# Will this change to a Trainium2 kernel pass its check?

The kernel runs 3 model parts in a row (electra, cnx2, lstm) on the 8 cores of one Trainium2 chip. It is written with Tile and Bass and kept as a source tree under src/, which a build step joins into one file. The check builds it, runs it in the instruction-level simulator with the race detector on, and compares the outputs with a reference. The source before the change passes.

## The change

~~~diff
--- a/src/cnx2/conv.py
+++ b/src/cnx2/conv.py
@@ -34,9 +34,9 @@
     norms.stats(k, rows, OWN, EPS, st, mv)
     norms.apply_halves(k, [n[:, :HALF], n[:, HALF:]], rows, OWN, mv)
     norms.turned(k, (2, 3), n, 4, OWN, COLS[b].cols(k, "g"), COLS[b].cols(k, "b"), hT)
-def run(k, b, port):
+def run(k, b):
     banks = conv(k, b)
     spin(k, 4, 8)
     norm(k, b, banks)
-    port.gather(k.sb(f"c{b}_hT")[:], "R p t c -> S p R t c")
+    k.x.gather(f"hTa{b}", k.sb(f"c{b}_hT")[:], "R p t c -> S p R t c")
 
--- a/src/cnx2/down.py
+++ b/src/cnx2/down.py
@@ -4,7 +4,7 @@
 from src.cnx2.config import CT, FM, HALO, OWN, T
 from src.cnx2.plan import COLS
 LEAD = 3
-def run(k, b, port, loads):
+def run(k, b, loads):
     ys, z = k.sb(f"c{b}_ys"), k.sb(f"c{b}_z")
     loads(k.stream.gate(behind=z[:, 0, :1]))
     banks = [k.ps(t, [P, T], F32, "down") for t in range(CT)]
@@ -21,7 +21,7 @@
             halos(k, s, ys)
         s.finished("pe", z, k.sb(f"c{b}_wdown"), k.sb(f"c{b}_sums"), k.sb("ones_f"))
         s.finished("dve", *banks, total, ys, k.sb(f"c{b}_plain"), k.sb(f"c{b}_grn"), k.sb(f"c{b}_li"), COLS[b].tile(k))
-    port.scatter(ys[:].rearrange("p s t c -> p s (t c)"), "R p S c -> S p R c")
+    k.x.scatter(f"yr{b}", ys[:].rearrange("p s t c -> p s (t c)"), "R p S c -> S p R c")
 def mean(k, b, s, total):
     nc, g, li, sums = k.nc, k.sb(f"c{b}_grn"), k.sb(f"c{b}_li"), k.sb(f"c{b}_sums")
     small, v = g[:, 3, :], nc.vector
--- a/src/cnx2/plan.py
+++ b/src/cnx2/plan.py
@@ -20,7 +20,7 @@
         Span(c + "res", (P, CT, cols), F32, "e_out" if b == 0 else "c0_sum", c + "sum"),
         Span(c + "n", (OWN, D), BF16, c + "conv", c + "conv"),
         Span(c + "hT", (P, CT, OWN), BF16, c + "conv", c + "up"),
-        Span(c + "hTa", (P, CORES, CT, OWN), BF16, "e_ffn" if b == 0 else "c0_down", c + "up"),
+        Span(c + "hTa", (P, CORES, CT, OWN), BF16, "begin", c + "up"),
         Span(c + "hid", (P, FM, T), BF16, c + "up", c + "down"),
         Span(c + "sq", (P, T), BF16, c + "up", c + "up"),
         Span(c + "z", (P, FM, T), BF16, c + "up", c + "down"),
@@ -28,9 +28,9 @@
         Span(c + "li", (P, CT), F32, c + "down", c + "down"),
         Span(c + "grn", (P, 4, FM), F32, c + "up", c + "down"),
         Span(c + "sum1", (1, 1), F32, c + "up", c + "down"),
-        Span(c + "sums", (1, CORES, 1), F32, c + "conv", c + "down"),
+        Span(c + "sums", (1, CORES, 1), F32, "begin", c + "down"),
         Span(c + "ys", (P, CORES, CT, cols), BF16, c + "conv", c + "sum"),
-        Span(c + "yr", (P, CORES, CT * cols), BF16, c + "conv", c + "sum"),
+        Span(c + "yr", (P, CORES, CT * cols), BF16, "begin", c + "sum"),
         Span(c + "st", (OWN, 2, 6), F32, c + "conv", c + "conv"),
         Span(c + "mv", (OWN, 4), F32, c + "conv", c + "conv"),
         *COLS[b].spans,
--- a/src/cnx2/up.py
+++ b/src/cnx2/up.py
@@ -3,8 +3,8 @@
 from src.common.types import ACT, ALU, CORES, F32, P
 from src.cnx2.config import CT, EPS, FF, FM, T
 from src.cnx2.plan import COLS
-def run(k, b, port, loads):
-    nc, h, hid = k.nc, k.sb(f"c{b}_hTa"), k.sb(f"c{b}_hid")
+def run(k, b, loads):
+    h, hid = k.sb(f"c{b}_hTa"), k.sb(f"c{b}_hid")
     loads(k.stream.gate(behind=h[:, 0, 0, :1]))
     wide = [k.ps(3 + m, [P, T], F32, "up") for m in range(FM)]
     plain = [k.ps((0, 1, 2, 7)[t], [P, T], F32, "plain") for t in range(4)]
@@ -22,7 +22,7 @@
         s.finished("dve", hid, k.sb(f"c{b}_z"), k.sb(f"c{b}_sq"), k.sb(f"c{b}_grn"))
         s.finished("pool", k.sb("half"))
         s.finished("one", total, k.sb(f"c{b}_sum1"))
-    port.gather(k.sb(f"c{b}_sum1")[:], "R o c -> S o R c")
+    k.x.gather(f"sums{b}", k.sb(f"c{b}_sum1")[:], "R o c -> S o R c")
 def widen(k, b, s, m, ps):
     nc, w, h, hid, g, sq = k.nc, *(k.sb(f"c{b}_{x}") for x in ("wup", "hTa", "hid", "grn", "sq"))
     last = group(k, ps[:, :], [(w[:, t, m * P : (m + 1) * P], h[:, :, t, :]) for t in range(CT)])
--- a/src/common/exchange.py
+++ b/src/common/exchange.py
@@ -3,44 +3,38 @@
 from concourse.replica_groups import get_cc_xor_peer_info
 from src.common.types import CORES, GROUP
 ARMS = 256
-class Port:
-    def __init__(self, c, dst):
-        self.c, self.dst = c, dst
-    def gather(self, src, pattern, **sizes):
-        self._send(src, repeat=pattern, sizes=sizes or None)
-    def scatter(self, src, pattern, **sizes):
-        self._send(src, rearrange=pattern, sizes=sizes or None)
-    def _send(self, src, **word):
-        inc = self.c.remote_dma_broadcast_einops(self.dst, src, remote_sem=self.c.sems[0], **word)
-        self.c.wait_inc(self.c.sems[0], inc, acquire=[self.dst])
-class Exchange:
-    def __init__(self, k):
-        self.k = k
-    @contextmanager
-    def open(self, dst, stream=None):
-        with self.k.tc.collective(replica_groups=GROUP, shared_outs=[dst], sems=1, stream=stream) as c:
-            yield Port(c, dst)
-    @contextmanager
-    def open_rank0(self, slots, stream="out", behind=None):
-        wholes, tc = [whole for whole, _ in slots], self.k.tc
+class Entry:
+    def __init__(self, k, c, buffers):
+        self.k, self.c = k, c
+        self.at = {name: (dst, sem) for (name, dst), sem in zip(buffers.items(), c.sems)}
+    def gather(self, name, src, pattern, **sizes):
+        self._send(name, src, repeat=pattern, sizes=sizes or None)
+    def scatter(self, name, src, pattern, **sizes):
+        self._send(name, src, rearrange=pattern, sizes=sizes or None)
+    def _send(self, name, src, **word):
+        dst, sem = self.at[name]
+        inc = self.c.remote_dma_broadcast_einops(dst, src, remote_sem=sem, **word)
+        self.c.wait_inc(sem, inc, acquire=[dst])
+    def to_rank0(self, name, slot, src, behind=None):
+        (dst, sem), pool = self.at[name], self.k.nc.gpsimd
         if behind is not None:
-            self.k.nc.gpsimd.tensor_copy(self.k.sb("scrap")[:1, :1], behind)
-        with tc.collective(replica_groups=GROUP, shared_outs=wholes, sems=1, stream=stream) as c:
-            def send(sources):
-                for arm in tc.SwitchCoreId([mybir.EngineType.Pool], n=ARMS):
-                    rank = arm.logical % CORES
-                    if rank:
-                        to = peer(arm, rank)
-                        for (_, slot), src in zip(slots, sources):
-                            c.remote_dma(
-                                slot(rank), src, remote_sem=c.sems[0],
-                                pid=to.peer_pid, routing_id=to.peer_routing_id, dma_engine_mask=to.peer_dma_mask,
-                            )
-                    else:
-                        c.wait_entry_barrier(synchronizes=wholes)
-                        queues = sum(peer(arm, r, sender=r).peer_dma_mask.bit_count() for r in range(1, CORES))
-                        c.wait_inc(c.sems[0], queues * len(slots), acquire=wholes)
-            yield send
+            pool.tensor_copy(self.k.sb("scrap")[:1, :1], behind)
+        for arm in self.k.tc.SwitchCoreId([mybir.EngineType.Pool], n=ARMS):
+            rank = arm.logical % CORES
+            if rank:
+                to = peer(arm, rank)
+                self.c.remote_dma(
+                    slot(rank), src, remote_sem=sem,
+                    pid=to.peer_pid, routing_id=to.peer_routing_id, dma_engine_mask=to.peer_dma_mask,
+                )
+            else:
+                queues = sum(peer(arm, r, sender=r).peer_dma_mask.bit_count() for r in range(1, CORES))
+                self.c.wait_inc(sem, queues, acquire=[dst])
 def peer(arm, xor, sender=0):
     return get_cc_xor_peer_info(arm.logical ^ sender, xor, node_id_4=arm.node_id_4)
+@contextmanager
+def entry(k, buffers):
+    with k.tc.collective(replica_groups=GROUP, shared_outs=list(buffers.values()), sems=len(buffers)) as c:
+        k.x = Entry(k, c, buffers)
+        yield
 
--- a/src/common/kernel.py
+++ b/src/common/kernel.py
@@ -1,12 +1,11 @@
 from src.common.arena import Arena
-from src.common.exchange import Exchange
 from src.common.stream import Stream
 class Kernel:
     def __init__(self, tc, ins, outs, stack, spans):
         self.tc, self.nc, self.ins, self.outs = tc, tc.nc, ins, outs
         self.arena = Arena(tc, stack, spans)
         self.stream = Stream(self)
-        self.exchange = Exchange(self)
+        self.x = None
         self._pid, self.flags = None, {}
     @property
     def pid(self):
--- a/src/electra/output.py
+++ b/src/electra/output.py
@@ -11,8 +11,7 @@
     clear_slots(k, k.sb("e_y")[:, 1:, :])
 def send(k, behind):
     y, n = k.sb("e_y"), HEAD + HALO + OWN
-    with k.exchange.open_rank0([(y[:n], lambda r: y[:n, r, :])], behind=behind) as send:
-        send([y[:n, 0, :]])
+    k.x.to_rank0("y0", lambda r: y[:n, r, :], y[:n, 0, :], behind)
 def store(k):
     y, n, out = k.sb("e_y"), HEAD + HALO + OWN, k.outs[0]
     k.nc.sync.dma_start(out=out[:FIRST, :].rearrange("(r p) n -> p r n", p=HEAD), in_=y[:HEAD])
--- a/src/electra/plan.py
+++ b/src/electra/plan.py
@@ -19,7 +19,7 @@
     Span("e_soft", (P, NT, 4), F32, "e_attn", "e_attn"),
     Span("e_oT", (E, T + HALO), BF16, "begin", "e_attn"),
     Span("e_mix", (E, CORES, NR), BF16, "e_attn", "e_proj"),
-    Span("e_mixT", (P, KT, NR), BF16, "e_attn", "e_proj"),
+    Span("e_mixT", (P, KT, NR), BF16, "begin", "e_proj"),
     Span("e_res", (NR, D), BF16, "begin", "e_proj"),
     Span("e_wo", (P, KT, D), BF16, "begin", "e_proj"),
     Span("e_orow", (1, 2 * D), BF16, "begin", "e_ffn"),
--- a/src/electra/proj.py
+++ b/src/electra/proj.py
@@ -32,5 +32,5 @@
 def project(k, sums):
     for c in range(KT):
         sums.add(k.sb("e_mixT")[:, c, :], k.sb("e_wo")[:, c, :], stop=c == KT - 1)
-    norm_transposed(k, sums, "g_a", "b_a", k.sb("e_x1T"), (2, 3, 4), (8, 4))
+    norm_transposed(k, sums, "g_a", "b_a", k.sb("e_x1T"), (2, 3, 4), (8, 2))
 
--- a/src/lstm/mlp.py
+++ b/src/lstm/mlp.py
@@ -1,7 +1,7 @@
 from src.common.matmul import copy, group
 from src.common.types import ACT, F32, P
 from src.lstm.config import FM, H, HT, Q, ROWS
-from src.lstm.plan import COLS, of, stream
+from src.lstm.plan import COLS, of
 def up(k, c, tiles=range(FM)):
     n, hid = of(k, c, "nTa"), of(k, c, "hid")
     for m in tiles:
@@ -15,11 +15,6 @@
         ps = k.ps((7, 4, 5)[n], [P, 512], F32, "mdown")
         group(k, ps[:], [(hid[:, m, :], k.sb(f"l_wmdown{m}")[:, cols]) for m in range(FM)])
         copy(k, ys[:, cols], ps[:], act=n % 2)
-def scatter(k, c, port):
-    port.scatter(of(k, c, "ys")[:], "R (S q) n -> S (R q) n", q=Q)
-def down(k, c, port):
-    partial(k, c)
-    scatter(k, c, port)
-def open_down(k, c):
-    return k.exchange.open(of(k, c, "yr")[:], stream=stream(c))
+def scatter(k, c):
+    k.x.scatter(f"yr{c}", of(k, c, "ys")[:], "R (S q) n -> S (R q) n", q=Q)
 
--- a/src/lstm/norm.py
+++ b/src/lstm/norm.py
@@ -1,18 +1,14 @@
 from src.common import norms
 from src.common.types import BF16
 from src.lstm.config import EPS, HS, HT, Q, ZP
-from src.lstm.plan import COLS, of, stream
+from src.lstm.plan import COLS, of
 def normalize(k, c):
     zr, n, mv = of(k, c, "zr"), of(k, c, "n"), of(k, c, "mv")
     norms.finish(k, zr[:, :, ZP:], Q, EPS, mv)
     norms.apply(k, n[:].rearrange("p (r n) -> p r n", n=HS), zr[:, :, :ZP].bitcast(BF16), Q, mv)
 def turned(k, c):
     norms.turned(k, (5, 6), of(k, c, "n"), HT - 2, Q, COLS.cols(k, "g_m"), COLS.cols(k, "b_m"), of(k, c, "nT"))
-def gather(k, c, port):
-    port.gather(of(k, c, "nT")[:], "R p t c -> S p R t c")
-def turn(k, c, port):
+def turn(k, c):
     turned(k, c)
-    gather(k, c, port)
-def open_turn(k, c):
-    return k.exchange.open(of(k, c, "nTa")[:], stream=stream(c))
+    k.x.gather(f"nTa{c}", of(k, c, "nT")[:], "R p t c -> S p R t c")
 
--- a/src/lstm/output.py
+++ b/src/lstm/output.py
@@ -23,9 +23,11 @@
     close_rows(k, c, open_rows(k, c))
 def clear(k):
     clear_slots(k, k.sb("l_y")[:])
-def open_send(k, parts, stream, behind=None):
-    y = k.sb("l_y")[:, parts.start : parts.stop, :]
-    return k.exchange.open_rank0([(y, lambda r: y[r * Q : (r + 1) * Q])], stream, behind), y[:Q]
+def memory(k, parts):
+    return k.sb("l_y")[:, parts.start : parts.stop, :]
+def send(k, name, parts, behind=None):
+    y = memory(k, parts)
+    k.x.to_rank0(name, lambda r: y[r * Q : (r + 1) * Q], y[:Q], behind)
 def store(k, c):
     k.nc.sync.dma_start(out=k.outs[2][c * ROWS : (c + 1) * ROWS, :], in_=k.sb("l_y")[:, c, :])
 
--- a/src/lstm/plan.py
+++ b/src/lstm/plan.py
@@ -11,17 +11,15 @@
     l = f"l{c}_"
     return [
         Span(l + "z", (ROWS, ZW), F32, "l_recur", "l_out"),
-        Span(l + "zr", (Q, CORES, ZW), F32, "l_recur", "l_out"),
+        Span(l + "zr", (Q, CORES, ZW), F32, "l_begin", "l_out"),
         Span(l + "mv", (Q, 4), F32, "l_recur", "l_out"),
         Span(l + "n", (Q, H), BF16, "l_recur", "l_out"),
         Span(l + "nT", (P, HT, Q), BF16, "l_recur", "l_out"),
-        Span(l + "nTa", (P, CORES, HT, Q), BF16, "l_recur", "l_out"),
+        Span(l + "nTa", (P, CORES, HT, Q), BF16, "l_begin", "l_out"),
         Span(l + "hid", (P, FM, ROWS), BF16, "l_recur", "l_out"),
         Span(l + "ys", (ROWS, H), BF16, "l_recur", "l_out"),
-        Span(l + "yr", (ROWS, H), BF16, "l_recur", "l_out"),
+        Span(l + "yr", (ROWS, H), BF16, "l_begin", "l_out"),
     ]
-def stream(c):
-    return f"rows{c % SETS}"
 def of(k, c, name):
     return k.sb(f"l{c % SETS}_{name}")
 SPANS = [
@@ -37,9 +35,9 @@
     Span("l_iota", (P, CT, HS), F32, "c0_up", "c1_up"),
     Span("l_sel", (P, CT, HS), BF16, "c1_up", "l_out"),
     Span("l_c", (P, CU), F32, "l_begin", "l_recur"),
-    Span("l_xg", (P, CORES, CT, POS), BF16, "c1_down", "l_recur"),
+    Span("l_xg", (P, CORES, CT, POS), BF16, "begin", "l_recur"),
     Span("l_xT", (P, CT, T), BF16, "l_begin", "l_out"),
-    Span("l_h", (P, STEPS + 1, KR, B), BF16, "c1_sum", "l_out"),
+    Span("l_h", (P, STEPS + 1, KR, B), BF16, "l_begin", "l_out"),
     *[Span(f"l_s{i}", (P, GATES, CU), F32, "l_begin", "l_recur") for i in range(2)],
     *[Span(f"l_t{i}", (P, 3, CU), F32, "l_begin", "l_recur") for i in range(2)],
     *[Span(f"l_hb{i}", (P, CU), BF16, "l_begin", "l_recur") for i in range(2)],
@@ -53,6 +51,10 @@
     *COLS.spans,
     *[s for c in range(SETS) for s in part_spans(c)],
 ]
+def buffers(k):
+    slots = {f"h{s}": k.sb("l_h")[:, s + 1].rearrange("p (a j) b -> p a (j b)", j=CH) for s in range(STEPS)}
+    parts = {f"{name}{c}": of(k, c, name)[:] for c in range(PARTS) for name in ("zr", "nTa", "yr")}
+    return slots | parts
 def specs(all8):
     return {
         "lstm_w_o": (None, all8),
--- a/src/lstm/proj.py
+++ b/src/lstm/proj.py
@@ -1,6 +1,6 @@
 from src.common.types import BF16, F32, P
 from src.lstm.config import B, CT, HS, KR, PART, Q, ZP
-from src.lstm.plan import of, stream
+from src.lstm.plan import of
 class Sums:
     def __init__(self, k, c):
         self.k, self.c = k, c
@@ -22,8 +22,7 @@
     z = of(k, c, "z")
     k.nc.vector.bn_stats(z[:, ZP:], ps[:])
     k.nc.scalar.copy(z[:, :ZP].bitcast(BF16), ps[:])
-    with k.exchange.open(of(k, c, "zr")[:], stream=stream(c)) as port:
-        port.scatter(z[:], "R (S q) n -> S q R n", q=Q)
+    k.x.scatter(f"zr{c}", z[:], "R (S q) n -> S q R n", q=Q)
 def open_part(k, c):
     sums = Sums(k, c)
     sums.inputs()
--- a/src/lstm/recur.py
+++ b/src/lstm/recur.py
@@ -1,6 +1,6 @@
 from src.common.warm import spin
 from src.lstm.cell import update
-from src.lstm.config import B, CH, CU, STEPS
+from src.lstm.config import B, CU, STEPS
 from src.lstm.gates import Gates
 REST = 4
 AHEAD = 6
@@ -10,21 +10,19 @@
     gates.state(stop=False)
     return gates
 def run(k, now, arrived, between):
-    h, x = k.sb("l_h"), k.sb("l_xT")
+    x = k.sb("l_xT")
     for step in range(STEPS):
-        slot = h[:, step + 1].rearrange("p (a j) b -> p a (j b)", j=CH)
-        with k.exchange.open(slot, stream="state") as port:
-            now.state() if step else now.inputs(stop=True)
-            arrived(step)
-            then = None
-            if step + 1 < STEPS:
-                rows = slice((step + 1) * B, (step + 2) * B)
-                then = Gates(k, step + 1, lambda t, rows=rows: x[:, t, rows])
-            hs = update(k, step, now.ps, lambda: then and then.inputs(AHEAD))
-            port.gather(hs[:], "R (p a) c -> S (R p) a c", a=CU // 16)
-            if then:
-                then.inputs()
-            now = then
+        now.state() if step else now.inputs(stop=True)
+        arrived(step)
+        then = None
+        if step + 1 < STEPS:
+            rows = slice((step + 1) * B, (step + 2) * B)
+            then = Gates(k, step + 1, lambda t, rows=rows: x[:, t, rows])
+        hs = update(k, step, now.ps, lambda: then and then.inputs(AHEAD))
+        k.x.gather(f"h{step}", hs[:], "R (p a) c -> S (R p) a c", a=CU // 16)
+        if then:
+            then.inputs()
+        now = then
         between(step)
         spin(k, 7, REST)
 
--- a/src/lstm/tail.py
+++ b/src/lstm/tail.py
@@ -8,9 +8,6 @@
         self.sums[c] = proj.open_part(self.k, c)
     def close_proj(self, c):
         proj.close_part(self.k, c, self.sums.pop(c))
-    def turn(self, c):
-        with norm.open_turn(self.k, c) as port:
-            norm.turn(self.k, c, port)
     def arrived(self, step):
         if 0 < step <= c_output.TILES:
             c_output.store(self.k, step - 1, self.k.stream.gate())
@@ -26,7 +23,7 @@
             norm.normalize(k, 0)
             self.open_proj(1)
         elif step == 6:
-            self.turn(0)
+            norm.turn(k, 0)
         elif step == 7:
             mlp.up(k, 0, (0, 1))
         elif step == 8:
@@ -36,9 +33,8 @@
             norm.normalize(k, 1)
             mlp.partial(k, 0)
         elif step == 10:
-            with mlp.open_down(k, 0) as port:
-                mlp.scatter(k, 0, port)
-            self.turn(1)
+            mlp.scatter(k, 0)
+            norm.turn(k, 1)
             self.open_proj(2)
         elif step == 11:
             mlp.up(k, 1)
@@ -46,27 +42,20 @@
         k = self.k
         self.close_proj(2)
         mlp.partial(k, 1)
-        with mlp.open_down(k, 1) as port:
-            mlp.scatter(k, 1, port)
+        mlp.scatter(k, 1)
         output.rows(k, 0)
-        with norm.open_turn(k, 2) as port:
-            norm.normalize(k, 2)
-            norm.turn(k, 2, port)
+        norm.normalize(k, 2)
+        norm.turn(k, 2)
         output.rows(k, 1)
-        opened, src = output.open_send(k, range(2), "out0", behind=plan.of(k, 2, "nTa")[:1, 0, 0, :1])
-        with opened as send:
-            send([src])
-        with mlp.open_down(k, 2) as port:
-            mlp.up(k, 2)
-            mlp.partial(k, 2)
-            mlp.scatter(k, 2, port)
+        output.send(k, "y01", range(2), behind=plan.of(k, 2, "nTa")[:1, 0, 0, :1])
+        mlp.up(k, 2)
+        mlp.partial(k, 2)
+        mlp.scatter(k, 2)
         output.store(k, 0)
         output.store(k, 1)
         banks = output.open_rows(k, 2)
-        opened, src = output.open_send(k, range(2, 3), "out1")
-        with opened as send:
-            spin(k, 2, 8)
-            output.close_rows(k, 2, banks)
-            send([src])
+        spin(k, 2, 8)
+        output.close_rows(k, 2, banks)
+        output.send(k, "y2", range(2, 3))
         output.store(k, 2)
 
--- a/src/schedule.py
+++ b/src/schedule.py
@@ -1,6 +1,7 @@
 from concourse import mybir
 from src.cnx2 import conv, down, plan as c_plan, taps, total, up
 from src.common import consts
+from src.common.exchange import entry
 from src.common.types import ACT, ALL
 from src.common.warm import idle, spin
 from src.electra import attention, ffn, output as e_output, plan as e_plan, proj, qkv
@@ -10,6 +11,9 @@
     return {**e_plan.specs(ALL), **c_plan.specs(ALL), **l_plan.specs(ALL)}
 def spans():
     return [*consts.SPANS, *e_plan.SPANS, *c_plan.SPANS, *l_plan.SPANS]
+def buffers(k):
+    blocks = {f"{name}{b}": k.sb(f"c{b}_{name}")[:] for b in range(2) for name in ("hTa", "sums", "yr")}
+    return {"mixT": k.sb("e_mixT")[:], **blocks, "y0": k.sb("e_y")[:], "xg": k.sb("l_xg")[:]}
 def electra(k):
     e_plan.load_first(k)
     consts.build(k)
@@ -20,22 +24,20 @@
     c_plan.load_mask(k)
     attention.prepare(k)
     e_plan.load_residual(k)
-    e_output.clear(k)
     spin(k, 7, 7)
     k.stage("e_qkv")
     qkv.transpose_x(k)
     spin(k, 7, 3)
     qkv.project(k)
     k.stage("e_attn")
-    with k.exchange.open(k.sb("e_mixT")[:]) as port:
-        attention.attend(k)
-        port.scatter(k.sb("e_mix")[:], "R (p a) S c -> S (R p) a c", a=4)
+    attention.attend(k)
+    k.x.scatter("mixT", k.sb("e_mix")[:], "R (p a) S c -> S (R p) a c", a=4)
     k.nc.scalar.preload_act_table(ACT.Gelu_apprx_tanh)
     k.stage("e_proj")
     e_plan.COLS.build(k, 6)
     ps = proj.open_sums(k)
     c_plan.COLS[0].build(k, 7)
-    spin(k, 5, 12)
+    spin(k, 5, 9)
     proj.project(k, ps)
     k.stage("e_ffn")
     gate = k.stream.gate()
@@ -63,37 +65,35 @@
     ),
 }
 def block(k, b):
-    ex, loads = k.exchange.open, {name: lambda g, f=f: f[b](k, g) for name, f in LOADS.items()}
-    with ex(k.sb(f"c{b}_hTa")[:]) as port:
-        k.stage(f"c{b}_conv")
-        loads["begin"](k.stream.gate())
-        if b == 0:
-            down.prepare(k)
-        conv.run(k, b, port)
+    loads, name = {n: lambda g, f=f: f[b](k, g) for n, f in LOADS.items()}, "l_wback" if b else "l_win"
+    k.stage(f"c{b}_conv")
+    loads["begin"](k.stream.gate())
+    if b == 0:
+        down.prepare(k)
+    conv.run(k, b)
     if b == 0:
         c_plan.COLS[1].build(k, 6)
         e_output.rows(k)
         conv.residual(k)
         taps.bias(k, 1)
         taps.build(k, 1, range(4))
-    name = "l_wback" if b else "l_win"
     place.place_six(k, name, 0, 3 if b else 4)
-    idle(k, 7, 4)
-    with ex(k.sb(f"c{b}_sums")[:]) as port:
-        k.stage(f"c{b}_up")
-        up.run(k, b, port, loads["up"])
+    idle(k, 7, 5)
+    k.stage(f"c{b}_up")
+    up.run(k, b, loads["up"])
     if b:
         begin.select(k)
         e_output.store(k)
     else:
         begin.count(k)
-    with ex(k.sb(f"c{b}_yr")[:]) as port:
-        k.stage(f"c{b}_down")
-        down.run(k, b, port, loads["down"])
+    k.stage(f"c{b}_down")
+    down.run(k, b, loads["down"])
     if b == 0:
         taps.build(k, 1, range(4, 6))
     place.place_six(k, name, 6, 3 if b else 4)
     place.double(k, [f"{name}{t}" for t in range(12)])
+    if b:
+        l_output.clear(k)
     idle(k, 7, 5)
 def cnx2(k):
     block(k, 0)
@@ -101,15 +101,12 @@
     e_output.send(k, k.sb("c0_yr")[:1, 0, :1])
     total.first(k)
     block(k, 1)
-    with k.exchange.open(k.sb("l_xg")[:]) as port:
-        k.stage("c1_sum")
-        total.last(k)
-        port.gather(k.sb("c_yT")[:], "R p t c -> S p R t c")
+    k.stage("c1_sum")
+    total.last(k)
+    k.x.gather("xg", k.sb("c_yT")[:], "R p t c -> S p R t c")
 def lstm(k):
-    k.stage("l_begin")
     place.place(k, "l_bin", act=False)
     place.double(k, ["l_bin"])
-    l_output.clear(k)
     begin.first_state(k)
     l_plan.COLS.build(k, 7)
     k.stage("l_recur")
@@ -123,7 +120,11 @@
 def run(k):
     e = mybir.EngineType
     with k.tc.manual_schedule(engines={e.PE, e.Activation, e.DVE, e.Pool, e.SP}):
-        electra(k)
-        cnx2(k)
-        lstm(k)
+        e_output.clear(k)
+        with entry(k, buffers(k)):
+            electra(k)
+            cnx2(k)
+        k.stage("l_begin")
+        with entry(k, l_plan.buffers(k) | {"y01": l_output.memory(k, range(2)), "y2": l_output.memory(k, range(2, 3))}):
+            lstm(k)
 
~~~

## Review

The change replaces per-transfer collectives by two long ones, each with one semaphore per buffer. The first question is how src/schedule.py orders stages, clears and loads around the two new entries.

~~~text
$ cat -n src/schedule.py | sed -n '1,80p'
1	from concourse import mybir
2	from src.cnx2 import conv, down, plan as c_plan, taps, total, up
3	from src.common import consts
4	from src.common.types import ACT, ALL
5	from src.common.warm import idle, spin
6	from src.electra import attention, ffn, output as e_output, plan as e_plan, proj, qkv
7	from src.lstm import begin, output as l_output, place, plan as l_plan, recur
8	from src.lstm.tail import Tail
9	def specs():
10	    return {**e_plan.specs(ALL), **c_plan.specs(ALL), **l_plan.specs(ALL)}
11	def spans():
12	    return [*consts.SPANS, *e_plan.SPANS, *c_plan.SPANS, *l_plan.SPANS]
13	def electra(k):
14	    e_plan.load_first(k)
15	    consts.build(k)
16	    begin.pick(k)
17	    e_plan.load_rest(k)
18	    for b in range(2):
19	        c_plan.load_params(k, b)
20	    c_plan.load_mask(k)
21	    attention.prepare(k)
22	    e_plan.load_residual(k)
23	    e_output.clear(k)
24	    spin(k, 7, 7)
25	    k.stage("e_qkv")
26	    qkv.transpose_x(k)
27	    spin(k, 7, 3)
28	    qkv.project(k)
29	    k.stage("e_attn")
30	    with k.exchange.open(k.sb("e_mixT")[:]) as port:
31	        attention.attend(k)
32	        port.scatter(k.sb("e_mix")[:], "R (p a) S c -> S (R p) a c", a=4)
33	    k.nc.scalar.preload_act_table(ACT.Gelu_apprx_tanh)
34	    k.stage("e_proj")
35	    e_plan.COLS.build(k, 6)
36	    ps = proj.open_sums(k)
37	    c_plan.COLS[0].build(k, 7)
38	    spin(k, 5, 12)
39	    proj.project(k, ps)
40	    k.stage("e_ffn")
41	    gate = k.stream.gate()
42	    for b in range(2):
43	        c_plan.load_weights(k, b, gate)
44	    l_plan.load_input(k, gate, range(4))
45	    y = ffn.ffn(k)
46	    taps.build(k, 0)
47	    taps.bias(k, 0)
48	    k.stage("e_out")
49	    ffn.finish(k, y)
50	    conv.take(k)
51	LOADS = {
52	    "begin": (
53	        lambda k, g: l_plan.load_input(k, g, range(4, 10)),
54	        lambda k, g: [l_plan.load_state(k, g, range(10, 12)), *(l_plan.load_up(k, g, i) for i in range(4))],
55	    ),
56	    "up": (
57	        lambda k, g: [l_plan.load_offset(k, g), l_plan.load_input(k, g, range(10, 12)), l_plan.load_state(k, g, range(6))],
58	        lambda k, g: [l_plan.load_small(k, g), l_plan.load_proj(k, g), l_plan.load_down(k, g, 0)],
59	    ),
60	    "down": (
61	        lambda k, g: l_plan.load_state(k, g, range(6, 10)),
62	        lambda k, g: [l_plan.load_down(k, g, m) for m in (1, 2)],
63	    ),
64	}
65	def block(k, b):
66	    ex, loads = k.exchange.open, {name: lambda g, f=f: f[b](k, g) for name, f in LOADS.items()}
67	    with ex(k.sb(f"c{b}_hTa")[:]) as port:
68	        k.stage(f"c{b}_conv")
69	        loads["begin"](k.stream.gate())
70	        if b == 0:
71	            down.prepare(k)
72	        conv.run(k, b, port)
73	    if b == 0:
74	        c_plan.COLS[1].build(k, 6)
75	        e_output.rows(k)
76	        conv.residual(k)
77	        taps.bias(k, 1)
78	        taps.build(k, 1, range(4))
79	    name = "l_wback" if b else "l_win"
80	    place.place_six(k, name, 0, 3 if b else 4)
~~~

The schedule loads and clears within the old stages. The new design rests on the collective's entry, exit, semaphore and barrier rules. This grep asks which pages describe the collective, its entry barrier and its shared outputs.

~~~text
$ grep -rnE 'entry_barrier|shared_outs|collective\(|wait_inc' docs
(library or docs, not printed)
~~~

The docs grep pointed to docs/trainium-docs/programming-models/02-tile.md lines 87, 120, 328 and 329. Which rules does the page give on the wait at an entry?

~~~text
$ cat -n docs/trainium-docs/programming-models/02-tile.md | sed -n '80,140p'
(library or docs, not printed)
~~~

How many entries does each entry pass as sems: what are STEPS, PARTS, SETS and the other lstm constants?

~~~text
$ grep -rnE . src/lstm/config.py
1:from src.common.types import CORES, P
2:STEPS = 12
3:B = 32
4:T = STEPS * B
5:H = 1536
6:IN = 768
7:KT = 2 * IN // P
8:CT = IN // P
9:HS = H // CORES
10:KR = H // P
11:HT = H // P
12:GATES = 4
13:CH = 4
14:CU = HS // CH
15:FF = 3072
16:FS = FF // CORES
17:FM = FS // P
18:EPS = 1e-5
19:POS = 48
20:PART = 4
21:PARTS = STEPS // PART
22:ROWS = PART * B
23:Q = ROWS // CORES
24:ZP = HS // 2
25:ZW = ZP + 6
26:NW = 2 * HS
27:NN = H // NW
~~~

STEPS is 12 and PART is 4, so PARTS is 3; the second entry takes 12 h slots, 3 times 3 part slots, and y01 and y2, 23 in all. Parts index tiles modulo SETS. What is SETS, and do two parts land in one tile?

~~~text
$ cat -n src/lstm/plan.py | sed -n '1,75p'
1	import concourse.bass as bass
2	import numpy as np
3	from src.common.arena import Span
4	from src.common.params import Columns
5	from src.common.types import BF16, CORES, F32, P
6	from src.lstm.config import B, CH, CT, CU, FM, FS, GATES, H, HS, HT, IN, KR, KT, PARTS, POS, Q, ROWS, STEPS, T, ZW
7	COLS = Columns("l", dict(b_mup=FM, g_m=HT, b_m=HT), "c1_up", "l_begin", "l_out")
8	RAW = (("e_ffn", "c0_conv"), ("c0_conv", "c0_down"), ("c0_up", "c1_conv"), ("c0_down", "c1_down"))
9	SETS = 3
10	def part_spans(c):
11	    l = f"l{c}_"
12	    return [
13	        Span(l + "z", (ROWS, ZW), F32, "l_recur", "l_out"),
14	        Span(l + "zr", (Q, CORES, ZW), F32, "l_recur", "l_out"),
15	        Span(l + "mv", (Q, 4), F32, "l_recur", "l_out"),
16	        Span(l + "n", (Q, H), BF16, "l_recur", "l_out"),
17	        Span(l + "nT", (P, HT, Q), BF16, "l_recur", "l_out"),
18	        Span(l + "nTa", (P, CORES, HT, Q), BF16, "l_recur", "l_out"),
19	        Span(l + "hid", (P, FM, ROWS), BF16, "l_recur", "l_out"),
20	        Span(l + "ys", (ROWS, H), BF16, "l_recur", "l_out"),
21	        Span(l + "yr", (ROWS, H), BF16, "l_recur", "l_out"),
22	    ]
23	def stream(c):
24	    return f"rows{c % SETS}"
25	def of(k, c, name):
26	    return k.sb(f"l{c % SETS}_{name}")
27	SPANS = [
28	    *[Span(f"l_win{t}_raw", (P, GATES, HS), BF16, *RAW[t // 6]) for t in range(KT)],
29	    *[Span(f"l_wback{r}_raw", (P, GATES, HS), BF16, *RAW[2 + r // 6]) for r in range(KR)],
30	    *[Span(f"l_win{t}", (P, CH, GATES, CU), BF16, RAW[t // 6][1], "l_recur") for t in range(KT)],
31	    *[Span(f"l_wback{r}", (P, CH, GATES, CU), BF16, RAW[2 + r // 6][1], "l_recur") for r in range(KR)],
32	    Span("l_bin_raw", (1, GATES, HS), BF16, "c1_up", "l_begin"),
33	    Span("l_bin", (1, CH, GATES, CU), BF16, "l_begin", "l_recur"),
34	    Span("l_h0", (B, H), BF16, "c1_up", "l_begin"),
35	    Span("l_c0", (P, HS), BF16, "c1_up", "l_begin"),
36	    Span("l_off", (P, 1), F32, "c0_conv", "c1_up"),
37	    Span("l_iota", (P, CT, HS), F32, "c0_up", "c1_up"),
38	    Span("l_sel", (P, CT, HS), BF16, "c1_up", "l_out"),
39	    Span("l_c", (P, CU), F32, "l_begin", "l_recur"),
40	    Span("l_xg", (P, CORES, CT, POS), BF16, "c1_down", "l_recur"),
41	    Span("l_xT", (P, CT, T), BF16, "l_begin", "l_out"),
42	    Span("l_h", (P, STEPS + 1, KR, B), BF16, "c1_sum", "l_out"),
43	    *[Span(f"l_s{i}", (P, GATES, CU), F32, "l_begin", "l_recur") for i in range(2)],
44	    *[Span(f"l_t{i}", (P, 3, CU), F32, "l_begin", "l_recur") for i in range(2)],
45	    *[Span(f"l_hb{i}", (P, CU), BF16, "l_begin", "l_recur") for i in range(2)],
46	    *[Span(f"l_hs{i}", (CU, P), BF16, "l_begin", "l_recur") for i in range(2)],
47	    Span("l_wo", (P, KR, HS), BF16, "c1_up", "l_out"),
48	    Span("l_brow", (1, HS + H), BF16, "c1_up", "l_out"),
49	    *[Span(f"l_wmup{t}", (P, 3, FS), BF16, "c1_conv", "l_out") for t in range(HT // 3)],
50	    *[Span(f"l_wmdown{m}", (P, H), BF16, "c1_up", "l_out") for m in range(FM)],
51	    Span("l_pick", (ROWS, Q), BF16, "begin", "l_out"),
52	    Span("l_y", (ROWS, PARTS, H), BF16, "begin", "l_out"),
53	    *COLS.spans,
54	    *[s for c in range(SETS) for s in part_spans(c)],
55	]
56	def specs(all8):
57	    return {
58	        "lstm_w_o": (None, all8),
59	        "lstm_b_o": (all8,),
60	        "lstm_w_mup": (None, all8),
61	        "lstm_b_mup": (all8,),
62	        "lstm_w_mdown": (all8, None),
63	    }
64	def load_input(k, gate, tiles):
65	    w = k.ins["lstm_w_in"][:, :].rearrange("(t p) (g n) -> p t g n", p=P, g=GATES)
66	    for t in tiles:
67	        win = k.sb(f"l_win{t}_raw")
68	        k.stream.load(win, [(win[:], w[:, t, :, bass.ds(k.pid * HS, HS)])], gate=gate)
69	def load_state(k, gate, tiles):
70	    w = k.ins["lstm_w_back"][:, :].rearrange("(p r) (g n) -> p r g n", p=P, g=GATES)
71	    for r in tiles:
72	        wback = k.sb(f"l_wback{r}_raw")
73	        k.stream.load(wback, [(wback[:], w[:, r, :, bass.ds(k.pid * HS, HS)])], gate=gate)
74	def load_small(k, gate):
75	    i, ld, mine = k.ins, k.stream.load, bass.ds(k.pid * HS, HS)
~~~

SETS is 3, so the parts 0 to 2 have separate zr, nTa and yr tiles and no slot is reused. Hazards to close: local writes into the exposed buffers (first_state, rows, clears). e_y is open to peers from the first entry. Where is e_y declared, and which local code writes the exposed tiles mixT, hTa, sums, yr, e_y, l_xg, l_h and l_y?

~~~text
$ grep -rnE 'mixT"|hTa"|_sums"|_yr"|"e_y"|"l_xg"|"l_h"|"l_y"|"(zr|nTa|yr)"|"yr|"e_mixT|first_state|def (clear|prepare|take|residual)' src
src/electra/proj.py:34:        sums.add(k.sb("e_mixT")[:, c, :], k.sb("e_wo")[:, c, :], stop=c == KT - 1)
src/electra/output.py:9:    copy(k, k.sb("e_y")[:NR, 0, :], ps[:NR, :], act=True)
src/electra/output.py:10:def clear(k):
src/electra/output.py:11:    clear_slots(k, k.sb("e_y")[:, 1:, :])
src/electra/output.py:13:    y, n = k.sb("e_y"), HEAD + HALO + OWN
src/electra/output.py:17:    y, n, out = k.sb("e_y"), HEAD + HALO + OWN, k.outs[0]
src/electra/plan.py:22:    Span("e_mixT", (P, KT, NR), BF16, "e_attn", "e_proj"),
src/electra/plan.py:34:    Span("e_y", (NR, CORES, D), BF16, "begin", "l_recur"),
src/electra/attention.py:36:def prepare(k):
src/cnx2/down.py:22:        s.finished("pe", z, k.sb(f"c{b}_wdown"), k.sb(f"c{b}_sums"), k.sb("ones_f"))
src/cnx2/down.py:26:    nc, g, li, sums = k.nc, k.sb(f"c{b}_grn"), k.sb(f"c{b}_li"), k.sb(f"c{b}_sums")
src/cnx2/down.py:44:def prepare(k):
src/cnx2/total.py:5:    yr = k.sb(f"c{b}_yr")
src/cnx2/plan.py:23:        Span(c + "hTa", (P, CORES, CT, OWN), BF16, "e_ffn" if b == 0 else "c0_down", c + "up"),
src/cnx2/plan.py:33:        Span(c + "yr", (P, CORES, CT * cols), BF16, c + "conv", c + "sum"),
src/cnx2/conv.py:9:def take(k):
src/cnx2/conv.py:14:def residual(k):
src/cnx2/up.py:7:    nc, h, hid = k.nc, k.sb(f"c{b}_hTa"), k.sb(f"c{b}_hid")
src/cnx2/up.py:27:    nc, w, h, hid, g, sq = k.nc, *(k.sb(f"c{b}_{x}") for x in ("wup", "hTa", "hid", "grn", "sq"))
src/schedule.py:30:    with k.exchange.open(k.sb("e_mixT")[:]) as port:
src/schedule.py:67:    with ex(k.sb(f"c{b}_hTa")[:]) as port:
src/schedule.py:82:    with ex(k.sb(f"c{b}_sums")[:]) as port:
src/schedule.py:90:    with ex(k.sb(f"c{b}_yr")[:]) as port:
src/schedule.py:101:    e_output.send(k, k.sb("c0_yr")[:1, 0, :1])
src/schedule.py:104:    with k.exchange.open(k.sb("l_xg")[:]) as port:
src/schedule.py:113:    begin.first_state(k)
src/common/clear.py:1:def clear(k, slots):
src/lstm/gates.py:20:        h = self.k.sb("l_h")
src/lstm/recur.py:8:    got = k.sb("l_xg")
src/lstm/recur.py:13:    h, x = k.sb("l_h"), k.sb("l_xT")
src/lstm/proj.py:18:        h, w = self.k.sb("l_h"), self.k.sb("l_wo")
src/lstm/proj.py:25:    with k.exchange.open(of(k, c, "zr")[:], stream=stream(c)) as port:
src/lstm/norm.py:6:    zr, n, mv = of(k, c, "zr"), of(k, c, "n"), of(k, c, "mv")
src/lstm/norm.py:17:    return k.exchange.open(of(k, c, "nTa")[:], stream=stream(c))
src/lstm/output.py:7:    zr, banks = of(k, c, "zr"), []
src/lstm/output.py:17:    y, out = of(k, c, "yr"), k.sb("l_y")
src/lstm/output.py:24:def clear(k):
src/lstm/output.py:25:    clear_slots(k, k.sb("l_y")[:])
src/lstm/output.py:27:    y = k.sb("l_y")[:, parts.start : parts.stop, :]
src/lstm/output.py:30:    k.nc.sync.dma_start(out=k.outs[2][c * ROWS : (c + 1) * ROWS, :], in_=k.sb("l_y")[:, c, :])
(53 lines in all)
~~~

The list shows no local producer for mixT, hTa or xg in those lines, while e_y row slot 0 is written at src/electra/output.py line 9 and e_y was already declared from begin. What does clear_slots use, now that it runs ahead of load_first and consts.build?

~~~text
$ grep -rnE . src/common/clear.py
1:def clear(k, slots):
2:    zeros = k.sb("zeros")[: slots.shape[0], :256]
3:    flat = slots.rearrange("p r n -> p (r n)").rearrange("p (r n) -> p r n", n=zeros.shape[-1])
4:    k.nc.scalar.copy(flat, zeros.unsqueeze(1).to_broadcast(list(flat.shape)))
~~~

l_h is exposed from the second entry, which precedes first_state. What do begin.py's pick, count, select and first_state touch, and on which engines?

~~~text
$ cat -n src/lstm/begin.py | sed -n '1,75p'
1	from src.common.types import ALU, AXIS, BF16, CORES, P
2	from src.lstm.config import B, CH, CT, HS, KR, POS, Q, ROWS
3	def take_input(k):
4	    got, x = k.sb("l_xg"), k.sb("l_xT")
5	    x = x[:].rearrange("p t (r c) -> p r t c", c=POS)
6	    k.nc.vector.tensor_copy(x[:, 0], got[:, 0])
7	    for r in range(1, CORES):
8	        k.nc.gpsimd.tensor_copy(x[:, r], got[:, r])
9	def first_state(k):
10	    h0, ident = k.sb("l_h0"), k.sb("ident")
11	    ps = k.ps(6, [P, KR, B], BF16, "h0T")
12	    for r in range(KR):
13	        k.nc.tensor.transpose(ps[:, r, :], h0[:, r::KR], ident[:B, :B])
14	    k.nc.vector.tensor_copy(k.sb("l_h")[:, 0], ps[:])
15	    c0, c = k.sb("l_c0"), k.sb("l_c")
16	    for j in range(CH):
17	        s = slice(B * j, B * (j + 1))
18	        k.nc.vector.tensor_single_scalar(c[s, :], c0[s, j::CH], 0.5, ALU.mult)
19	def pick(k):
20	    rows = k.sb("ident")[:ROWS, :ROWS].rearrange("p (r q) -> p q r", q=Q)
21	    with k.nc.allow_low_precision("a sum of zeros and one 1"):
22	        k.nc.vector.tensor_reduce(k.sb("l_pick")[:], rows, AXIS.X, ALU.add)
23	def count(k):
24	    k.nc.gpsimd.iota(k.sb("l_iota")[:], [[P, CT], [-1, HS]], base=0, channel_multiplier=1, allow_small_or_imprecise_dtypes=True)
25	def select(k):
26	    k.nc.vector.tensor_single_scalar(k.sb("l_sel")[:], k.sb("l_iota")[:], k.sb("l_off")[:, 0:1], ALU.is_equal)
~~~

clear.py line 4 reads the tile zeros on the scalar engine. In the changed run, e_output.clear precedes electra, and consts.build is inside electra. Does consts.build, or code traced earlier, write zeros?

~~~text
$ grep -rnE zeros src
src/common/clear.py:2:    zeros = k.sb("zeros")[: slots.shape[0], :256]
src/common/clear.py:3:    flat = slots.rearrange("p r n -> p (r n)").rearrange("p (r n) -> p r n", n=zeros.shape[-1])
src/common/clear.py:4:    k.nc.scalar.copy(flat, zeros.unsqueeze(1).to_broadcast(list(flat.shape)))
src/common/warm.py:4:    z = k.sb("zeros")
src/common/consts.py:6:    Span("zeros", (P, 512), BF16, "begin", LAST),
src/common/consts.py:16:    v.memset(k.sb("zeros")[:], 0.0)
src/lstm/begin.py:21:    with k.nc.allow_low_precision("a sum of zeros and one 1"):
~~~

Over src, the memset at src/common/consts.py line 16 is the writer of zeros that the grep shows. Is that line in build, and what else does build do before it?

~~~text
$ cat -n src/common/consts.py | sed -n '1,40p'
1	from concourse.masks import make_identity
2	from src.common.arena import Span
3	from src.common.stages import LAST
4	from src.common.types import BF16, F32, P
5	SPANS = [
6	    Span("zeros", (P, 512), BF16, "begin", LAST),
7	    Span("ident", (P, P), BF16, "begin", LAST),
8	    Span("ones", (P, 512), BF16, "begin", LAST),
9	    Span("ones_f", (P, P), F32, "begin", LAST),
10	    Span("minus_half", (P, 1), F32, "begin", LAST),
11	    Span("half", (P, 1), F32, "begin", LAST),
12	    Span("scrap", (1, 1), BF16, "begin", LAST),
13	]
14	def build(k):
15	    v = k.nc.vector
16	    v.memset(k.sb("zeros")[:], 0.0)
17	    make_identity(k.nc, k.sb("ident")[:])
18	    v.memset(k.sb("ones")[:], 1.0)
19	    v.memset(k.sb("ones_f")[:], 1.0)
20	    v.memset(k.sb("minus_half")[:], -0.5)
21	    v.memset(k.sb("half")[:], 0.5)
~~~

The changed order seems to trace the reader of zeros before the memset. Is consts.build called from anywhere besides src/schedule.py, such as main.py, ahead of schedule.run?

~~~text
$ grep -rnE 'consts|schedule\.run|\brun\(k|TileContext\(|def build' src
src/main.py:8:        schedule.run(Kernel(tc, ins, outs, stack, schedule.spans()))
src/cnx2/down.py:7:def run(k, b, port, loads):
src/cnx2/conv.py:37:def run(k, b, port):
src/cnx2/taps.py:4:def build(k, b, tiles=range(CT)):
src/cnx2/up.py:6:def run(k, b, port, loads):
src/schedule.py:3:from src.common import consts
src/schedule.py:12:    return [*consts.SPANS, *e_plan.SPANS, *c_plan.SPANS, *l_plan.SPANS]
src/schedule.py:15:    consts.build(k)
src/schedule.py:72:        conv.run(k, b, port)
src/schedule.py:84:        up.run(k, b, port, loads["up"])
src/schedule.py:92:        down.run(k, b, port, loads["down"])
src/schedule.py:120:    recur.run(k, gates, tail.arrived, tail.between)
src/schedule.py:123:def run(k):
src/common/params.py:19:    def build(self, k, bank):
src/common/consts.py:14:def build(k):
src/lstm/recur.py:12:def run(k, now, arrived, between):
~~~

The call of consts.build is line 15 of src/schedule.py, inside electra. The call sites decide the order in the program. How does the library treat a read of a tile with no writer yet: an error at build, or NaN or an uninitialized read in the simulator?

~~~text
$ grep -rnE '[Uu]ninitiali[sz]ed|unwritten|never written|read before' lib/concourse
(library or docs, not printed)
~~~

bass_interp_rust.pyi line 462 says unwritten bytes raise by default. The zeros hazard is decided by src/common/clear.py line 4, src/common/consts.py line 16 and the order in schedule.py. Does the changed kernel stop at that read?

## Verdict

1. The change opens one collective for electra and cnx2 and one for lstm, with one semaphore per buffer. To clear e_y before the first entry signal, it moves e_output.clear(k) ahead of electra(k).
2. Before, consts.build (src/schedule.py line 15) preceded the clear (line 23). src/common/clear.py line 4 has the scalar engine copy from zeros; the memset at src/common/consts.py line 16 writes zeros, and a grep over src shows no other writer. Tile orders the copy behind a write traced earlier.
3. Now the copy is traced first, so no earlier write exists to wait for, and the memset waits behind the copy as a later overwrite. The copy reads unwritten SBUF. bass_interp_rust.pyi line 462 says such reads raise by default. This weighs most and fires.
4. Slot reuse between lstm parts is closed: SETS is 3 (src/lstm/plan.py line 9) and PARTS is 3, so each part has its own tiles.
5. first_state writes l_h slot 0 (src/lstm/begin.py line 14), while the changed buffers start at slot step + 1: closed.
6. Open: a limit on the 9 and 23 semaphores, the arena top, the e_y write of slot 0 beside peers' slots, the spin counts, and the order of sends on the single stream. A refusal at build would come first, but these weigh less than step 3.

Forecast: bad read.

## The check

~~~text
tile_stack_electra_cnx2_lstm.py: 45 modules, 1425 lines
E   concourse.bass_interp.WorkerFailure: Worker process crashed during simulation: 1 (exit code 1), 2 (exit code 1), 3 (exit code 1), 4 (exit code 1), 5 (exit code 1), 6 (exit code 1), 7 (exit code 1), 8 (exit code 1)
E   Worker 1 raised RuntimeError: Attempt to read data for sbuf tensor zeros_103 (id: 7) accessed memory that's uninitialized [len(self.mem_ids) = 212]
E   caused by RuntimeError: in instruction I-104: OpDebugInfo(OpDebugInfoData { op_name: None, tensorizer_id: None, filename: Some("tile_stack_electra_cnx2_lstm.py"), lineno: Some(460), bass_funcname: Some("common_clear__clear"), kernel_name: Some("test_tile_stack_electra_cnx2_lstm:timed_kernel"), 
E   (The other workers' errors are in this exception's `raised`, and on stderr.)
1 failed
~~~

## Finding the cause

The run confirmed that common_clear__clear reads the uninitialized zeros tile. The cure is to build the constants ahead of the clear. What are the exact lines of the changed schedule around consts.build, e_output.clear and load_first?

~~~text
$ grep -rnE 'consts\.build|e_output\.clear|load_first|with entry|electra\(k\)|manual_schedule|begin\.pick' src/schedule.py
17:def electra(k):
18:    e_plan.load_first(k)
19:    consts.build(k)
20:    begin.pick(k)
122:    with k.tc.manual_schedule(engines={e.PE, e.Activation, e.DVE, e.Pool, e.SP}):
123:        e_output.clear(k)
124:        with entry(k, buffers(k)):
125:            electra(k)
128:        with entry(k, l_plan.buffers(k) | {"y01": l_output.memory(k, range(2)), "y2": l_output.memory(k, range(2, 3))}):
~~~

The listing showed consts.build at line 19 inside electra and the clear at line 123 ahead of the entry. Does building the constants ahead of the clear make the run pass, or does one of the hazards left open appear?

The message names an uninitialized read of the SBUF tile zeros, in common_clear__clear. Line 4 of src/common/clear.py has the scalar engine copy zeros into the slots of e_y. The grep over src showed one write of zeros, the memset at src/common/consts.py line 16, and consts.build is called at line 19 of the changed src/schedule.py, inside electra. The change moved e_output.clear(k) to line 123, ahead of electra(k), so the copy is traced before the memset and has no write to wait for; the memset comes as a later overwrite instead. The patch calls consts.build just before the clear, which stays ahead of the entry, so that the entry's signal still covers the cleared e_y.

~~~diff
--- a/src/schedule.py
+++ b/src/schedule.py
@@ -16,7 +16,6 @@
     return {"mixT": k.sb("e_mixT")[:], **blocks, "y0": k.sb("e_y")[:], "xg": k.sb("l_xg")[:]}
 def electra(k):
     e_plan.load_first(k)
-    consts.build(k)
     begin.pick(k)
     e_plan.load_rest(k)
     for b in range(2):
@@ -120,6 +119,7 @@
 def run(k):
     e = mybir.EngineType
     with k.tc.manual_schedule(engines={e.PE, e.Activation, e.DVE, e.Pool, e.SP}):
+        consts.build(k)
         e_output.clear(k)
         with entry(k, buffers(k)):
             electra(k)
~~~

The read of zeros finds the memset's bytes, and the uninitialized read does not return. The kernel likely builds and passes; the hazards of the earlier trace that stayed open past the build, such as the e_y write of slot 0 beside peers' slots, could still show.

~~~text
tile_stack_electra_cnx2_lstm.py: 45 modules, 1425 lines
Relative error of output 0 in the simulator: 4.383e-03
Relative error of output 1 in the simulator: 5.666e-03
Relative error of output 2 in the simulator: 6.750e-03
1 passed
~~~

The fix was run again with one part left out at a time (lines of the changed kernel):
- src/schedule.py:19: not needed, the check passes without it.
- src/schedule.py:123: needed, the last part left.

What is left of the fix, which passes:

~~~diff
--- a/src/schedule.py
+++ b/src/schedule.py
@@ -120,6 +120,7 @@
 def run(k):
     e = mybir.EngineType
     with k.tc.manual_schedule(engines={e.PE, e.Activation, e.DVE, e.Pool, e.SP}):
+        consts.build(k)
         e_output.clear(k)
         with entry(k, buffers(k)):
             electra(k)
~~~

## Why

The change moved e_output.clear(k) in src/schedule.py ahead of electra(k), while consts.build(k) stayed inside electra. Line 4 of src/common/clear.py copies the tile zeros into e_y on the scalar engine, and the memset that writes zeros is line 16 of src/common/consts.py, so the copy was traced before that write. The changed kernel stopped with an uninitialized read of zeros_103 in common_clear__clear. With consts.build(k) added just before the clear, the check passed, whether or not the later call inside electra was kept.

In these runs, the clear of e_y, which copies zeros, failed when it was traced ahead of every memset of zeros, and it held in the source before the change and in the passing version, where such a memset was traced first.

Read before the verdict: src/schedule.py:1-80, docs/trainium-docs/programming-models/02-tile.md:80-140, src/lstm/plan.py:1-75, src/lstm/begin.py:1-75, src/common/consts.py:1-40.
